# Will this change to a Trainium2 kernel pass its check?

The kernel runs 3 model parts in a row (pe, gru, lumina) on the 8 cores of one Trainium2 chip. It is written with Tile and Bass and kept as a source tree under src/, which a build step joins into one file. The check builds it, runs it in the instruction-level simulator with the race detector on, and compares the outputs with a reference. The source before the change passes.

## The change

~~~diff
--- a/src/pe/first.py
+++ b/src/pe/first.py
@@ -51,8 +51,9 @@
     def product(self, n, which, line=None):
         for part in project.product(self.k, self.p, n, which, line):
             part()
+    def turn_values(self, n, at, free):
+        project.turn_values(self.k, self.p, n, at, free)
     def values(self, n, line):
-        project.turn_values(self.k, self.p, n, (self.k.act, self.tables[2]))
         project.values(self.k, self.p, n, line)
     def spread(self, *which):
         sb, c = self.k.sb, CHUNKS[LOCAL]
@@ -87,10 +88,10 @@
         k.pool.chain(k.nc.gpsimd.memset(k.sb.pe_xo[rows, 1], 0.0))
     f.sums(0, 0, 1)
     f.root(0)
+    f.sums(1, 0)
+    f.scale(0)
     warm(k, project.BANK_SPARE, 3)
     f.early()
-    f.sums(1, 0)
-    f.scale(0)
     f.turn(0)
     f.sums(1, 1)
     f.root(1)
@@ -123,40 +124,49 @@
     f.summed(0, K, k.act)
     f.summed(0, Q, k.dve)
     f.table(1)
+    warm(k, BANKS_TILE[norm.OWN][0], 8)
     f.ready(1)
     f.product(1, K)
     f.product(1, Q)
     f.angled(1, K)
     f.summed(1, K, k.act)
+    f.ready(2)
+    f.product(2, K)
     f.angled(1, Q)
-    f.product(1, V, k.dve)
-    f.summed(1, Q, k.dve)
+    f.summed(1, Q, k.act)
+    f.angled(2, K)
     f.blank(8, 9)
     consts.load_minus(k, loads.minus)
     vectors.load_late(k, loads.late)
-    f.ready(2)
-    f.product(2, K)
     p = f.p
+    part = project.product(k, p, 1, V, k.dve, 4)
+    part[0]()
+    part[1]()
+    f.summed(2, K, k.act)
+    s = attention.begin(k, p, f.n)
+    for i in (2, 3):
+        s.early(k, 1)
+        part[i]()
     calls = lambda which, bank, free: project.product(k, p, 2, which, None, 4, bank, free)
     part = calls(Q, project.BANKS_PRODUCT[V], lambda: p.raw[1, V])
-    s = attention.begin(k, p, f.n)
+    f.turn_values(0, 0, (k.act, f.tables[2]))
     for i in range(2):
         s.early(k, 1)
         part[i]()
-    f.angled(2, K)
-    part[2]()
-    part[3]()
-    f.summed(2, K, k.act)
-    loads.minus.done(k.pe)
-    s.early(k, 2)
+    f.turn_values(1, 256, (k.act, f.tables[2]))
     f.values(0, k.act)
     f.values(1, k.act)
-    f.angled(2, Q)
+    loads.minus.done(k.pe)
     def queries():
         k.pe.after(*p.values[2])
         f.summed(2, Q, k.act, project.BANK_SPARE)
-    p.beside = (*calls(V, project.BANK_SPARE, lambda: p.values[1]), lambda: None)
-    p.late = (lambda: f.values(2, k.act), lambda: None, queries)
+    def last_values():
+        f.angled(2, Q)
+        f.turn_values(2, 0, p.values[1])
+        f.values(2, k.act)
+    part = (*part[2:], *calls(V, project.BANK_SPARE, lambda: p.values[1]))
+    p.beside = (part[0], lambda: [part[1](), part[2]()], part[3], part[4], part[5])
+    p.late = (lambda: None, last_values, lambda: None, queries)
     p.vectors = f.vectors
     return p, s
 
--- a/src/pe/project.py
+++ b/src/pe/project.py
@@ -74,21 +74,20 @@
     outs = [(slice(64 * h, 64 * h + 64), dst[0:64, h, t0 : t0 + cols], line) for h in range(2)]
     bank = BANKS_TURN[which] if bank is None else bank
     s.turns[n, which] = rope.add(k, s.read[n, which][1], bank, cols, sb.pe_t1[:, which, 0:cols], sb.pe_t2[:, which, 0:cols], outs)
-def turn_values(k, s, n, free):
-    _, _, _, cols, _, _ = CHUNKS[ORDER[n]]
-    ps = k.sb.bank_bf(BANK_SPARE)[:, 0:cols]
+def turn_values(k, s, n, at, free):
+    cols = CHUNKS[ORDER[n]][3]
+    ps = k.sb.bank_bf(BANK_SPARE)[:, at : at + cols]
     k.pe.after(*free)
     k.pe.after(*s.raw[n, V])
-    k.pe.after(*s.values.get(n - 1, (k.act, 0)))
-    for at in range(0, cols, P):
-        inst = k.nc.tensor.transpose(ps[:, at : at + P], raw(k, n, V)[:, at : at + P], k.sb.k_ident[:, :])
-    s.turned[n] = k.pe.mark(inst)
-    s.read[n, V] = k.pe, s.turned[n]
+    for t in range(0, cols, P):
+        inst = k.nc.tensor.transpose(ps[:, t : t + P], raw(k, n, V)[:, t : t + P], k.sb.k_ident[:, :])
+    s.turned[n] = ps, k.pe.mark(inst)
+    s.read[n, V] = k.pe, k.pe.n
 def values(k, s, n, line):
     _, _, t0, cols, _, _ = CHUNKS[ORDER[n]]
-    tiles = slice(t0 // P, (t0 + cols) // P)
-    src = k.sb.bank_bf(BANK_SPARE)[:, 0:cols].rearrange("p (t h e) -> p t h e", h=2, e=64)
+    tiles, ps, mark = slice(t0 // P, (t0 + cols) // P), s.turned[n][0], max(mark for _, mark in s.turned.values())
+    src = ps.rearrange("p (t h e) -> p t h e", h=2, e=64)
     dst = k.sb.pe_va[:, tiles].rearrange("p t (q e) -> p t q e", e=64)[:, :, 0:4:3]
-    line.after(k.pe, s.turned[n])
+    line.after(k.pe, mark)
     s.values[n] = line, line.mark((k.nc.scalar.copy if line is k.act else k.nc.vector.tensor_copy)(dst, src))
 
~~~

## Review

The diff reorders tensor work in first.py and gives turn_values a method of its own in first.py, apart from values; in project.py it changes the columns and waits of the two functions. This look asks how src/pe/first.py defines its sums, scale, early, turn, ready, product, angled, summed and values steps before the change.

~~~text
$ cat -n src/pe/first.py | sed -n '1,80p'
1	from src.common import banks, consts, rope, tables, vectors
2	from src.common.warm import warm
3	from src.lumina import mod
4	from src.pe import attention, norm, project
5	from src.pe.config import CHUNKS, GATHERED, LOCAL, ORDER, by_block
6	from src.pe.project import K, Q, V
7	IDLE = (4, 2, 1)
8	BANKS_TILE = banks.of("tile")[:2], banks.of("tile")[2:3], banks.of("tile")[3:]
9	def blank(k, i):
10	    sb, j, h = k.sb, i // 2 % 2, i % 2
11	    cols = slice(640 * j, 640 * j + 640)
12	    part, value = ((sb.pe_qa[64:128, h, cols], 0.0), (sb.pe_ka[64:128, h, cols], 1.0), (sb.pe_va[:, 5 * h : 5 * h + 5, 64:192], 1.0))[i // 4]
13	    k.pool.after(k.pool, k.pool.n)
14	    return k.pool.chain(k.nc.gpsimd.memset(part, value))
15	def gathered(table, cols):
16	    src, out = cols.rearrange("p (t i c h) -> p i c h t", t=8, i=8, c=8), []
17	    for i in GATHERED:
18	        first, blocks, at, n, _, _ = CHUNKS[i]
19	        dst = table[:, at : at + n].rearrange("p (c i h t) -> p i c h t", c=8, i=blocks, t=8)
20	        out.append((dst, src[:, first : first + blocks]))
21	    return out
22	class First:
23	    def __init__(self, k, loads):
24	        self.k, self.loads, self.n, self.p = k, loads, norm.Norm(), project.Chunks()
25	        self.angles, self.fold, self.make, self.tables = rope.Tables(k.sb.pe_angx, project.BANK_SPARE), project.Fold(), {}, {}
26	    def sums(self, t, *halves):
27	        norm.sums(self.k, self.n, t, self.loads.x[t], halves)
28	    def root(self, t):
29	        norm.root(self.k, self.n, t)
30	    def blank(self, *parts):
31	        for i in parts:
32	            self.p.blank = blank(self.k, i)
33	    def scale(self, t):
34	        norm.scale(self.k, self.n, t)
35	    def turn(self, t):
36	        norm.turn(self.k, self.n, t, BANKS_TILE[t], project.BANK_SPARE, IDLE[t])
37	    def send(self):
38	        norm.send(self.k, self.n, BANKS_TILE[norm.OWN])
39	    def keep(self, t):
40	        norm.keep(self.k, self.n, t, BANKS_TILE[t])
41	    def early(self):
42	        self.vector = vectors.turn_early(self.k, self.loads.early, project.BANKS_PRODUCT[V])
43	    def bias(self):
44	        project.fold_bias(self.k, self.fold, self.loads.qkv, self.vector)
45	    def gain(self):
46	        project.fold_gain(self.k, self.fold, self.vector)
47	    def ready(self, n):
48	        for pair in self.fold.scaled:
49	            self.k.pe.after(*pair)
50	        norm.ready(self.k, self.n, self.k.pe, ORDER[n])
51	    def product(self, n, which, line=None):
52	        for part in project.product(self.k, self.p, n, which, line):
53	            part()
54	    def values(self, n, line):
55	        project.turn_values(self.k, self.p, n, (self.k.act, self.tables[2]))
56	        project.values(self.k, self.p, n, line)
57	    def spread(self, *which):
58	        sb, c = self.k.sb, CHUNKS[LOCAL]
59	        tables = (sb.pe_cosT, sb.pe_sinT)
60	        self.loads.angles.done(self.k.pool)
61	        if which:
62	            jobs = [(sb.pe_angn[:, a], lambda cols, a=a: gathered(tables[a], cols)) for a in which]
63	        else:
64	            jobs = [(sb.pe_angn2[:, a], lambda cols, a=a: [(by_block(tables[a], c), cols.rearrange("p (i c b) -> p i c b", c=8, b=16))]) for a in range(2)]
65	        self.make[which] = self.angles.spread(self.k, jobs)
66	    def table(self, *which):
67	        mark = self.make[which]()
68	        for n in (1, 2) if which else (0,):
69	            self.tables[n] = mark
70	    def angled(self, n, which):
71	        project.angled(self.k, self.p, n, self.tables[n], which)
72	    def summed(self, n, which, line, bank=None):
73	        project.summed(self.k, self.p, n, which, line, bank)
74	    def vectors(self):
75	        k = self.k
76	        self.p.turns[2, Q].hold(k.pe)
77	        k.cols = vectors.turn(k, self.loads.late, project.BANK_SPARE)
78	    def condition(self):
79	        k = self.k
80	        k.pe.after(k.dve, self.vector)
~~~

The First class methods are shown: values called turn_values then values, and vectors turns on BANK_SPARE. This look asks for the order of the steps in the remainder of src/pe/first.py.

~~~text
$ cat -n src/pe/first.py | sed -n '78,157p'
78	    def condition(self):
79	        k = self.k
80	        k.pe.after(k.dve, self.vector)
81	        k.silu = mod.condition(k, self.loads.cond, project.BANKS_PRODUCT[V])
82	        tables.use(k, tables.ATTENTION)
83	def run(k, loads):
84	    f = First(k, loads)
85	    loads.consts.done(k.pe)
86	    for rows in (slice(32, 64), slice(64, 128)):
87	        k.pool.chain(k.nc.gpsimd.memset(k.sb.pe_xo[rows, 1], 0.0))
88	    f.sums(0, 0, 1)
89	    f.root(0)
90	    warm(k, project.BANK_SPARE, 3)
91	    f.early()
92	    f.sums(1, 0)
93	    f.scale(0)
94	    f.turn(0)
95	    f.sums(1, 1)
96	    f.root(1)
97	    f.send()
98	    f.sums(2, 0, 1)
99	    f.root(2)
100	    f.condition()
101	    f.scale(1)
102	    f.turn(1)
103	    f.keep(1)
104	    f.scale(2)
105	    f.turn(2)
106	    f.keep(2)
107	    f.bias()
108	    f.gain()
109	    f.blank(0, 1)
110	    f.spread()
111	    warm(k, project.BANK_SPARE, 3)
112	    f.table()
113	    f.spread(0)
114	    f.ready(0)
115	    f.product(0, K)
116	    f.product(0, Q)
117	    f.angled(0, K)
118	    f.table(0)
119	    f.product(0, V, k.dve)
120	    f.angled(0, Q)
121	    f.spread(1)
122	    f.blank(2, 3, 4, 5, 6, 7)
123	    f.summed(0, K, k.act)
124	    f.summed(0, Q, k.dve)
125	    f.table(1)
126	    f.ready(1)
127	    f.product(1, K)
128	    f.product(1, Q)
129	    f.angled(1, K)
130	    f.summed(1, K, k.act)
131	    f.angled(1, Q)
132	    f.product(1, V, k.dve)
133	    f.summed(1, Q, k.dve)
134	    f.blank(8, 9)
135	    consts.load_minus(k, loads.minus)
136	    vectors.load_late(k, loads.late)
137	    f.ready(2)
138	    f.product(2, K)
139	    p = f.p
140	    calls = lambda which, bank, free: project.product(k, p, 2, which, None, 4, bank, free)
141	    part = calls(Q, project.BANKS_PRODUCT[V], lambda: p.raw[1, V])
142	    s = attention.begin(k, p, f.n)
143	    for i in range(2):
144	        s.early(k, 1)
145	        part[i]()
146	    f.angled(2, K)
147	    part[2]()
148	    part[3]()
149	    f.summed(2, K, k.act)
150	    loads.minus.done(k.pe)
151	    s.early(k, 2)
152	    f.values(0, k.act)
153	    f.values(1, k.act)
154	    f.angled(2, Q)
155	    def queries():
156	        k.pe.after(*p.values[2])
157	        f.summed(2, Q, k.act, project.BANK_SPARE)
~~~

The First methods forward to project, norm and vectors. This look asks which banks, waits and marks src/pe/project.py uses for product, angled, summed and the start of turn_values.

~~~text
$ cat -n src/pe/project.py | sed -n '1,80p'
1	from src.common import banks, rope
2	from src.common.names import ACT, P
3	from src.pe import norm
4	from src.pe.config import CHUNKS, KC, ORDER
5	Q, K, V = range(3)
6	BANKS_PRODUCT, BANKS_TURN, BANK_SPARE = [banks.of(n) for n in ("q", "k", "v")], banks.of("pair"), banks.of("spare")
7	BY_ACT = (0, 1)
8	class Fold:
9	    scaled, columns = (), 0
10	def fold_bias(k, f, weights, early):
11	    nc, sb = k.nc, k.sb
12	    weights.done(k.pe)
13	    k.pe.after(k.dve, early)
14	    ps = sb.bank(BANKS_PRODUCT[Q])
15	    for i in range(3):
16	        for c in range(KC):
17	            nc.tensor.matmul(ps[:, i : i + 1], lhsT=sb.w_qkv[:, i, c], rhs=sb.v_ba[:, c : c + 1], start=(c == 0), stop=False)
18	        inst = nc.tensor.matmul(ps[:, i : i + 1], lhsT=sb.v_bqkv[:, i], rhs=sb.k_ones[0:1, 0:1], start=False, stop=True)
19	    f.columns = k.pe.mark(inst)
20	def fold_gain(k, f, early):
21	    nc, sb = k.nc, k.sb
22	    for line in (k.act, k.dve):
23	        line.after(k.pe, f.columns)
24	        line.after(k.dve, early)
25	    nc.vector.tensor_copy(sb.v_cqk[:, :], sb.bank(BANKS_PRODUCT[Q])[:, 0:3])
26	    for c in range(KC):
27	        w, gain = sb.w_qkv[:, :, c], sb.v_gaf[:, c : c + 1]
28	        if c in BY_ACT:
29	            by_act = nc.scalar.activation(out=w, in_=w, func=ACT.Copy, scale=gain)
30	        else:
31	            by_dve = nc.vector.tensor_scalar_mul(w, w, gain)
32	    f.scaled = (k.act, k.act.mark(by_act)), (k.dve, k.dve.mark(by_dve))
33	class Chunks:
34	    def __init__(self):
35	        self.raw, self.read, self.turns, self.turned, self.values = {}, {}, {}, {}, {}
36	def raw(k, n, which):
37	    cols = CHUNKS[ORDER[n]][3]
38	    return (k.sb.pe_vb[:, n % 2] if which == V else k.sb.pe_qb[:, n % 2, which])[:, 0:cols]
39	def product(k, s, n, which, line=None, parts=1, bank=None, free=None):
40	    nc, sb, i, each = k.nc, k.sb, ORDER[n], KC // parts
41	    ps = sb.bank(BANKS_PRODUCT[which] if bank is None else bank)[:, 0 : CHUNKS[i][3]]
42	    def part(first):
43	        if n and not first:
44	            k.pe.after(*(free() if free else s.raw[n - 1, which]))
45	        for c in range(first, first + each):
46	            inst = nc.tensor.matmul(ps, lhsT=sb.w_qkv[:, which, c], rhs=norm.columns(k, i, c), start=(c == 0), stop=(c == KC - 1))
47	        if first + each == KC:
48	            out(inst)
49	    def out(inst):
50	        copier, dst, bias = line or k.act, raw(k, n, which), sb.v_cqk[:, which : which + 1]
51	        copier.after(k.pe, k.pe.mark(inst))
52	        copier.after(*s.read.get((n - 2, which), (k.act, 0)))
53	        if copier is k.act:
54	            inst = nc.scalar.activation(out=dst, in_=ps, func=ACT.Identity, bias=bias, scale=1.0)
55	        else:
56	            inst = nc.vector.tensor_scalar_add(dst, ps, bias)
57	        s.raw[n, which] = copier, copier.mark(inst)
58	    return [lambda at=at: part(at) for at in range(0, KC, each)]
59	def angled(k, s, n, tables, which):
60	    sb = k.sb
61	    _, _, t0, cols, _, _ = CHUNKS[ORDER[n]]
62	    before = s.turns.get((n - 1, which))
63	    k.dve.after(k.act, tables)
64	    s.read[n, which] = k.dve, rope.products(
65	        k, raw(k, n, which), s.raw[n, which], sb.pe_cosT[:, t0 : t0 + cols], sb.pe_sinT[:, t0 : t0 + cols],
66	        sb.pe_t1[:, which, 0:cols], sb.pe_t2[:, which, 0:cols], before.turned if before else None,
67	    )
68	def summed(k, s, n, which, line, bank=None):
69	    sb = k.sb
70	    _, _, t0, cols, _, _ = CHUNKS[ORDER[n]]
71	    dst, before = (sb.pe_qa, sb.pe_ka)[which], s.turns.get((n - 1, which))
72	    if before:
73	        before.hold(k.pe)
74	    outs = [(slice(64 * h, 64 * h + 64), dst[0:64, h, t0 : t0 + cols], line) for h in range(2)]
75	    bank = BANKS_TURN[which] if bank is None else bank
76	    s.turns[n, which] = rope.add(k, s.read[n, which][1], bank, cols, sb.pe_t1[:, which, 0:cols], sb.pe_t2[:, which, 0:cols], outs)
77	def turn_values(k, s, n, free):
78	    _, _, _, cols, _, _ = CHUNKS[ORDER[n]]
79	    ps = k.sb.bank_bf(BANK_SPARE)[:, 0:cols]
80	    k.pe.after(*free)
~~~

Lines 36 to 80 show raw slots alternating by n % 2, and the first part of a product with n above 0 waiting on free or s.raw. The use of p.beside and p.late decides the order on the tensor engine. This look asks how early in src/pe/attention.py is written.

~~~text
$ cat -n src/pe/attention.py | sed -n '1,80p'
1	from src.common import banks, softmax
2	from src.common.names import AXIS, P
3	from src.pe.config import CHUNKS, ORDER, SCALE, TILES
4	PIECES = ((0, 512), (512, 768))
5	BANKS_NARROW, BANKS_WIDE, BANKS_FIRST = banks.of("max")[:1], banks.of("max")[1:2], banks.of("max_first")[::2]
6	BANKS_SCORE, BANKS_OUT, BANKS_EARLY = banks.of("score"), banks.of("out"), banks.of("tile")[:2]
7	JOBS = [(j, h) for j in range(len(CHUNKS)) for h in range(2)]
8	WAIT, SPARE = 0, 15
9	EARLY = 1
10	LATER = (1, 3)
11	class State:
12	    def __init__(self, k, p):
13	        self.p = p
14	        self.narrow, self.wide, self.wide_first = (softmax.Pass(slots) for slots in (BANKS_NARROW, BANKS_WIDE, BANKS_FIRST))
15	        self.score_ring, self.early_ring = softmax.Pass(BANKS_SCORE), softmax.Pass(BANKS_EARLY)
16	        self.rows, self.scored, self.weighed, self.inverse, self.divided = {}, {}, {}, {}, {}
17	        self.first, self.maxes, row = [], [], None
18	        for i, job in enumerate(JOBS):
19	            first, second, finish = max_units(k, self, job, i < EARLY)
20	            self.first += first if i < EARLY else []
21	            units = second if i < EARLY else [unit for pair in zip(first, second) for unit in pair]
22	            at = 0 if i == 1 else 2
23	            self.maxes += [*units[:at], *([row] if row else []), *units[at:]]
24	            row = finish
25	        self.maxes += [lambda: None, row]
26	    def early(self, k, count):
27	        for _ in range(count):
28	            self.first.pop(0)()
29	def max_units(k, s, job, early):
30	    sb, nc = k.sb, k.nc
31	    j, h = job
32	    _, _, t0, n, _, _ = CHUNKS[j]
33	    tiles = n // P
34	    m, marks = sb.pe_m1[:, h, 0:tiles], []
35	    def unit(t, i):
36	        k0, width = PIECES[i]
37	        if (t, i) == (0, 0):
38	            s.p.turns[ORDER.index(j), 0].hold(k.pe)
39	        ring = ((s.early_ring if early else s.narrow), (s.wide if s.score_ring.count else s.wide_first))[i]
40	        softmax.max_unit(k, ring, sb.pe_qa[:, h, t0 + t * P : t0 + (t + 1) * P], sb.pe_ka[:, h], k0, width, sb.pe_m2[:, h, t, i : i + 1])
41	        if (t, i) == (tiles - 1, 1):
42	            k.dve.after(*ring.read[ring.count - 1])
43	            marks.append(k.dve.mark(nc.vector.reduce_max(out=m, in_=sb.pe_m2[:, h, 0:tiles], axis=AXIS.X)))
44	    def finish():
45	        s.rows[job] = k.act, softmax.max_rows(k, m, marks[0], tiles, s.narrow, sb.pe_qa[64:65, h, t0 : t0 + n], k.act)
46	    return [lambda t=t: unit(t, 0) for t in range(tiles)], [lambda t=t: unit(t, 1) for t in range(tiles)], finish
47	def units_of(job):
48	    tiles = 512 // CHUNKS[job[0]][3]
49	    return [(job, t, tiles) for t in range(0, TILES, tiles)]
50	def score(k, s, job, t, tiles):
51	    sb, (j, h) = k.sb, job
52	    _, _, t0, n, _, _ = CHUNKS[j]
53	    probs = (sb.pe_PT0, sb.pe_PT1)[h]
54	    if t == 0:
55	        k.pe.after(*s.rows[job])
56	    free = (k.pe, s.weighed.get((j - 1, h, t + tiles - 1)))
57	    keys = [sb.pe_ka[:, h, u * P : (u + 1) * P] for u in range(t, t + tiles)]
58	    s.scored[job, t] = softmax.score_unit(k, s.score_ring, sb.pe_qa[:, h, t0 : t0 + n], keys, n, SCALE, probs[:, t : t + tiles, 0:n], free)
59	def value(k, s, job, t, tiles):
60	    sb, (j, h) = k.sb, job
61	    n = CHUNKS[j][3]
62	    probs = (sb.pe_PT0, sb.pe_PT1)[h]
63	    if t == 0:
64	        k.pe.after(k.dve, s.divided.get((j - 1, h)))
65	    for u in range(t, t + tiles):
66	        s.weighed[j, h, u] = softmax.value_unit(k, sb.bank(BANKS_OUT[h])[:, 0:n], sb.pe_va[:, u, h * P : h * P + P], probs[:, u, 0:n], s.scored[job, t], u == 0, u == TILES - 1)
67	def invert(k, s, job):
68	    sb, (j, h) = k.sb, job
69	    n = CHUNKS[j][3]
70	    mine, sums = softmax.halves(h == 1)
71	    k.act.after(k.pe, s.weighed[j, h, TILES - 1])
72	    k.act.after(k.dve, s.divided.get((j - 1, h)))
73	    k.act.chain(softmax.log(k, sb.pe_ln[mine, 0:n], sb.bank(BANKS_OUT[h])[sums, 0:n]))
74	    s.inverse[job] = k.act.mark(softmax.inverse(k, sb.pe_rl[mine, 0:n], sb.pe_ln[mine, 0:n]))
75	def divide(k, s, job):
76	    sb, (j, h) = k.sb, job
77	    _, _, _, n, each, own = CHUNKS[j]
78	    mine = softmax.halves(h == 1)[0]
79	    src = sb.bank(BANKS_OUT[h])[mine, 0:n].rearrange("p (c w) -> p c w", w=each)
80	    rec = sb.pe_rl[mine, 0:n].rearrange("p (c w) -> p c w", w=each)
~~~

attention.early runs max units on the early ring at BANKS_EARLY, and the closure unit in max_units, at tile 0 and piece 0, makes PE wait for the Q turn of chunk j. This look asks which waits and which banks rope.products, rope.add, turned and hold use in src/common/rope.py.

~~~text
$ cat -n src/common/rope.py | sed -n '1,80p'
1	from src.common.names import P
2	class Tables:
3	    def __init__(self, wide, bank):
4	        self.wide, self.bank, self.turned, self.copied = wide, bank, 0, 0
5	    def spread(self, k, jobs):
6	        nc, at = k.nc, 0
7	        k.pool.after(k.pe, self.turned)
8	        for angles, _ in jobs:
9	            n = angles.shape[1]
10	            src = angles.unsqueeze(3).broadcast_to([P, n, 32, 2])
11	            for half in range(2):
12	                spread = k.pool.mark(nc.gpsimd.tensor_copy(self.wide[:, at : at + n, half], src))
13	            at += n
14	        return lambda: self.turn(k, jobs, spread)
15	    def turn(self, k, jobs, spread):
16	        nc, sb, at = k.nc, k.sb, 0
17	        k.pe.after(k.pool, spread)
18	        k.pe.after(k.act, self.copied)
19	        ps, todo = sb.bank_bf(self.bank), []
20	        for angles, copies in jobs:
21	            n = angles.shape[1]
22	            for t in range(at, at + n):
23	                src = self.wide[:, t].rearrange("p h i two -> p (h i two)")
24	                inst = nc.tensor.transpose(ps[:, t * P : (t + 1) * P], src, sb.k_ident[:, :])
25	            todo += copies(ps[:, at * P : (at + n) * P])
26	            at += n
27	        self.turned = k.pe.mark(inst)
28	        k.act.after(k.pe, self.turned)
29	        for dst, src in todo:
30	            self.copied = k.act.mark(nc.scalar.copy(dst, src))
31	        return self.copied
32	class Turn:
33	    def __init__(self, raw, turned, read):
34	        self.raw, self.turned, self.read = raw, turned, read
35	    def hold(self, line):
36	        for pair in self.read:
37	            line.after(*pair)
38	def products(k, raw, raw_mark, cos, sin, t1, t2, free):
39	    k.dve.after(*raw_mark)
40	    k.dve.after(k.pe, free)
41	    k.nc.vector.tensor_mul(t1, raw, cos)
42	    return k.dve.mark(k.nc.vector.tensor_mul(t2, raw, sin))
43	def add(k, mark, bank, n, t1, t2, outs):
44	    nc, sb = k.nc, k.sb
45	    ps = sb.bank(bank)[:, 0:n]
46	    k.pe.after(k.dve, mark)
47	    nc.tensor.matmul(ps, lhsT=sb.k_ident[:, :], rhs=t1, start=True, stop=False)
48	    turned = k.pe.mark(nc.tensor.matmul(ps, lhsT=sb.k_turn[:, :], rhs=t2, start=False, stop=True))
49	    read = []
50	    for rows, dst, line in outs:
51	        line.after(k.pe, turned)
52	        read.append((line, line.mark((nc.scalar.copy if line is k.act else nc.vector.tensor_copy)(dst, ps[rows]))))
53	    return Turn(mark, turned, read)
~~~

This look asks where p.beside and p.late run in the rest of src/pe/attention.py.

~~~text
$ cat -n src/pe/attention.py | sed -n '80,150p'
80	    rec = sb.pe_rl[mine, 0:n].rearrange("p (c w) -> p c w", w=each)
81	    k.dve.after(k.act, s.inverse[job])
82	    s.divided[job] = k.dve.mark(k.nc.vector.tensor_mul(sb.pe_mix[mine, :, own : own + each], src, rec))
83	    if h == 1:
84	        k.pool.after(k.dve, s.divided[job])
85	        k.x.scatter(f"mix{j}", sb.pe_mixall[:, :, own : own + each], sb.pe_mix[:, :, own : own + each])
86	        if j < 2:
87	            k.x.arrived(k.pool, f"mix{j}")
88	def begin(k, p, n):
89	    for which in range(2):
90	        p.turns[1, which].hold(k.pe)
91	    k.pe.after(k.pool, p.blank)
92	    for pair in n.copied.values():
93	        k.pe.after(*pair)
94	    return State(k, p)
95	def run(k, p, s, behind_projections, after_maxes):
96	    for n in (0, 2):
97	        p.turns[n, 1].hold(k.pe)
98	    for n, which in ((1, 0), (2, 1)):
99	        k.pe.after(*p.raw[n, which])
100	    k.pe.after(*s.early_ring.read[s.early_ring.count - 1])
101	    maxes = s.maxes
102	    units = [unit for job in JOBS for unit in units_of(job)]
103	    later, last = {}, []
104	    for call in p.beside:
105	        maxes.pop(0)()
106	        call()
107	    k.pe.after(*s.wide_first.read[s.wide_first.count - 1])
108	    beside = len(maxes)
109	    for i in range(len(units) + 2 + LATER[-1]):
110	        if i < len(units):
111	            score(k, s, *units[i])
112	        if i < len(p.late):
113	            p.late[i]()
114	        if i == len(p.late):
115	            p.vectors()
116	            behind_projections()
117	        while maxes and len(maxes) > beside - (i + 1 - WAIT) * beside / (len(units) - SPARE - WAIT):
118	            maxes.pop(0)()
119	            if not maxes:
120	                last = after_maxes()
121	        if last:
122	            last.pop(0)()
123	        if 2 <= i < len(units) + 2:
124	            job, t, tiles = units[i - 2]
125	            k.pe.after(*p.values[(1, 1, 1, 1, 2, 2, 2, 2, 0, 0)[t]])
126	            value(k, s, job, t, tiles)
127	            if t + tiles == TILES:
128	                later[i + LATER[0]] = lambda job=job: invert(k, s, job)
129	                later[i + LATER[1]] = lambda job=job: divide(k, s, job)
130	        if i in later:
131	            later[i]()
132	    return s
~~~

This look asks which bank numbers the names q, k, v, pair, spare, tile, max, max_first, score and out map to in src/common/banks.py.

~~~text
$ cat -n src/common/banks.py | sed -n '1,60p'
1	from src.common.stages import STAGES
2	ROWS = (
3	    ("tile", (0, 1, 4, 5), "start", "qkv", ()),
4	    ("q", (2,), "start", "qkv", ()),
5	    ("k", (3,), "start", "qkv", ()),
6	    ("pair", (4, 5), "start", "qkv", ("tile",)),
7	    ("v", (6,), "start", "qkv", ()),
8	    ("spare", (7,), "start", "qkv", ()),
9	    ("max", (0, 1, 2), "att", "att", ()),
10	    ("max_first", (1, 2, 3, 4), "att", "att", ("max",)),
11	    ("score", (3, 4, 5), "att", "att", ("max_first",)),
12	    ("out", (6, 7), "att", "att", ()),
13	    ("own", (1, 2), "att", "att", ("max", "max_first")),
14	    ("mod", (0,), "att", "att", ("max",)),
15	    ("wo", (0, 1, 2, 3), "wo", "wo", ()),
16	    ("norm_b", (0, 1), "wo", "wo", ("wo",)),
17	    ("wo_b", (6,), "wo", "wo", ()),
18	    ("norm", (4, 5), "wo", "wo", ()),
19	    ("warm_wo", (3,), "wo", "wo", ("wo",)),
20	    ("up", (0, 1, 2, 3, 6, 7, 4, 5), "up", "up", ()),
21	    ("down", (0, 1, 2, 3), "down", "down", ()),
22	    ("rows0", (4, 7), "gru_out", "gru_out", ()),
23	    ("gate_rx", (0, 1), "gru", "gru", ()),
24	    ("gate_z", (2, 3), "gru", "gru", ()),
25	    ("gate_h", (4,), "gru", "gru", ()),
26	    ("state", (5, 6), "down", "gru", ()),
27	    ("warm_gru", (7,), "gru", "gru", ()),
28	    ("shift", (7, 3), "gru", "gru", ("gate_z", "warm_gru")),
29	    ("angles", (1,), "gru", "gru", ("gate_rx",)),
30	    ("late", (1, 3), "gru", "gru_out", ("gate_rx", "gate_z", "shift", "angles")),
31	    ("norm_x", (0, 2), "gru_out", "l_in", ()),
32	    ("rows1_late", (5,), "gru_out", "l_in", ()),
33	    ("down_last", (5,), "l_in", "l_in", ("rows1_late",)),
34	    ("warm_in", (3,), "l_in", "l_in", ()),
35	    ("pack", (0, 1, 2), "l_qkv", "l_qkv", ()),
36	    ("mean", (3, 4), "l_qkv", "l_qkv", ()),
37	    ("rows0_last", (5,), "l_qkv", "l_qkv", ()),
38	    ("l_v", (6, 7), "l_qkv", "l_qkv", ()),
39	    ("l_score", (0, 1, 2), "l_att", "l_att", ()),
40	    ("l_max", (3, 4, 5), "l_att", "l_att", ()),
41	    ("l_out", (3, 4, 5), "l_att", "l_att", ("l_max",)),
42	    ("l_row", (6, 7), "l_att", "l_att", ()),
43	    ("warm_att", (7,), "l_att", "l_att", ("l_row",)),
44	    ("early", (7,), "l_att", "l_att", ("l_row", "warm_att")),
45	    ("part", (0, 1, 2, 6), "l_wo", "l_wo", ()),
46	    ("sum", (7, 0), "l_wo", "l_wo", ("part",)),
47	    ("rows1_early", (2,), "l_wo", "l_wo", ("part",)),
48	    ("l_norm", (3, 4), "l_wo", "l_wo", ()),
49	    ("warm_wo2", (5,), "l_wo", "l_wo", ()),
50	    ("gate", (0, 2), "l_ff", "l_ff", ()),
51	    ("gated", (1, 6), "l_ff", "l_ff", ()),
52	    ("part2", (3, 4, 5, 7), "l_down", "l_down", ()),
53	    ("sum2", (0, 6), "l_down", "l_down", ()),
54	    ("rows2", (1, 2), "l_down", "l_down", ()),
55	)
56	def checked(rows):
57	    stage, table = STAGES.index, {}
58	    for i, (name, banks, first, last, _) in enumerate(rows):
59	        for other, others, a, b, _ in rows[:i]:
60	            meet = stage(first) <= stage(b) and stage(a) <= stage(last) and set(banks) & set(others)
~~~

Banks are tile 0, 1, 4, 5, q 2, k 3, v 6, spare 7, and out is 6, 7. This look asks which chunks, widths and orders src/pe/config.py gives, as they decide the column offsets 0 and 256 of the turned values.

~~~text
$ cat -n src/pe/config.py | sed -n '1,60p'
1	from src.common.names import CORES, P
2	TOKENS, WIDTH, HIDDEN = 1280, 1024, 4096
3	KC = WIDTH // P
4	TILES = TOKENS // P
5	OWN = TOKENS // CORES
6	EPS = 1e-5
7	SCALE = 0.125
8	CHUNKS = ((0, 4, 0, 512, 64, 0), (4, 4, 512, 512, 64, 64), (8, 2, 1024, 256, 32, 128))
9	GATHERED, LOCAL = (0, 1), 2
10	ORDER = (LOCAL, *GATHERED)
11	def by_block(ap, chunk):
12	    _, blocks, at, n, _, _ = chunk
13	    return ap[:, at : at + n].rearrange("p (c i b) -> p i c b", c=CORES, i=blocks)
~~~

This look asks what norm.sums, root, scale and turn do and which waits each holds, since scale(0) and sums(1, 0) now stand before warm and early.

~~~text
$ cat -n src/pe/norm.py | sed -n '1,80p'
1	from src.common import consts
2	from src.common.names import ALU, CORES, P
3	from src.common.warm import warm
4	from src.pe.config import CHUNKS, EPS, GATHERED, KC, LOCAL
5	OWN, LAST = 0, (1, 2)
6	class Norm:
7	    def __init__(self):
8	        self.sums, self.stats, self.roots, self.rows, self.turned, self.copied = {}, {}, {}, {}, {}, {}
9	def rows_of(k, t):
10	    return k.sb.pe_x[:, t - 1] if t else k.sb.pe_xo[:, 0]
11	def sums(k, s, t, x_batch, halves):
12	    x_batch.done(k.dve)
13	    for half in halves:
14	        s.sums[t] = k.dve.mark(k.nc.vector.bn_stats(k.sb.v_st[:, t, half], rows_of(k, t)[:, 512 * half : 512 * half + 512]))
15	def root(k, s, t):
16	    nc, sb, rs = k.nc, k.sb, k.sb.v_rs[:, t : t + 1]
17	    k.dve.after(k.dve, s.sums[t])
18	    s.stats[t] = k.dve.mark(nc.vector.bn_aggr(sb.v_mv[:, t], sb.v_st[:, t].rearrange("p a b -> p (a b)")))
19	    k.pool.after(k.dve, s.stats[t])
20	    k.pool.chain(nc.gpsimd.tensor_scalar_add(rs, sb.v_mv[:, t, 1:2], EPS))
21	    s.roots[t] = k.pool.mark(consts.inverse_root(k, rs, 1))
22	def scale(k, s, t):
23	    nc, sb = k.nc, k.sb
24	    k.dve.after(k.pool, s.roots[t])
25	    k.dve.after(k.dve, s.stats[t])
26	    s.rows[t] = k.dve.mark(
27	        nc.vector.tensor_scalar(out=sb.pe_hn[:, t], in0=rows_of(k, t), scalar1=sb.v_mv[:, t, 0:1], scalar2=sb.v_rs[:, t : t + 1], op0=ALU.subtract, op1=ALU.mult)
28	    )
29	def turn(k, s, t, banks, spare, idle):
30	    warm(k, spare, idle)
31	    k.pe.after(k.dve, s.rows[t])
32	    for i, ps in enumerate(turned(k, banks)):
33	        for c in range(ps.shape[1]):
34	            chunk = i * ps.shape[1] + c
35	            inst = k.nc.tensor.transpose(ps[:, c], k.sb.pe_hn[:, t, chunk:1024:KC], k.sb.k_ident[:, :])
36	        s.turned[t, i] = k.pe.mark(inst)
37	def turned(k, banks):
38	    each = KC // len(banks)
39	    return [k.sb.bank_bf(bank)[:, 0 : each * P].rearrange("p (k t) -> p k t", k=each) for bank in banks]
40	def send(k, s, banks):
41	    nc, hs, half = k.nc, k.sb.pe_hs, KC // 2
42	    for i, (line, copy, ps) in enumerate(zip((k.act, k.dve), (nc.scalar.copy, nc.vector.tensor_copy), turned(k, banks))):
43	        line.after(k.pe, s.turned[OWN, i])
44	        dst = hs[:, half * i : half * i + half].rearrange("p k (i b) -> p k i b", b=16)
45	        s.copied[OWN, i] = line, line.mark(copy(dst, ps.rearrange("p k (b i) -> p k i b", i=8)))
46	        k.pool.after(*s.copied[OWN, i])
47	    k.x.gather("h", k.sb.pe_hT[:, :, :, :].rearrange("p r k t -> p r (k t)"), hs[:, :, :].rearrange("p k t -> p (k t)"))
48	def keep(k, s, t, banks):
49	    _, blocks, _, _, _, _ = CHUNKS[LOCAL]
50	    dst = k.sb.pe_hT2[:, :, :].rearrange("p k (c i b) -> p k i c b", c=CORES, i=blocks)[:, :, t - LAST[0]]
51	    k.act.after(k.pe, s.turned[t, 0])
52	    s.copied[t] = k.act, k.act.mark(k.nc.scalar.copy(dst, turned(k, banks)[0].rearrange("p k (c b) -> p k c b", b=16)))
53	def columns(k, i, c):
54	    own, n = CHUNKS[i][5], CHUNKS[i][4]
55	    return k.sb.pe_hT[:, :, c, own : own + n] if i in GATHERED else k.sb.pe_hT2[:, c]
56	def ready(k, s, line, i):
57	    if i in GATHERED:
58	        k.x.arrived(line, "h")
59	    for t in () if i in GATHERED else LAST:
60	        line.after(*s.copied[t])
~~~

This look asks what warm writes and which waits it carries, as a warm call of eight rounds now lands on a tile bank.

~~~text
$ cat -n src/common/warm.py | sed -n '1,40p'
1	def warm(k, bank, count):
2	    rhs = k.sb.k_mats[:, :, :].rearrange("p a b -> p (a b)")
3	    for _ in range(count):
4	        k.nc.tensor.matmul(k.sb.bank(bank), lhsT=k.sb.k_ident[:, :], rhs=rhs, start=True, stop=True)
~~~

This look asks how the softmax ring of src/common/softmax.py waits for its slots in max_unit and score_unit.

~~~text
$ cat -n src/common/softmax.py | sed -n '1,80p'
1	from src.common.names import ACT, AXIS, P
2	class Pass:
3	    def __init__(self, banks):
4	        self.banks, self.count, self.written, self.read = banks, 0, {}, {}
5	    def take(self, k):
6	        u = self.count
7	        self.count += 1
8	        if u >= len(self.banks):
9	            k.pe.after(*self.read[u - len(self.banks)])
10	        return u, self.banks[u % len(self.banks)]
11	def max_unit(k, ring, q, keys, k0, n, out):
12	    nc = k.nc
13	    u, bank = ring.take(k)
14	    ps = k.sb.bank(bank, -(-n // 512))
15	    for at in range(0, n, 512):
16	        m = min(512, n - at)
17	        inst = nc.tensor.matmul(ps[:, at : at + m], lhsT=q, rhs=keys[:, k0 + at : k0 + at + m], start=True, stop=True)
18	    ring.written[u] = k.pe.mark(inst)
19	    k.dve.after(k.pe, ring.written[u])
20	    ring.read[u] = (k.dve, k.dve.mark(nc.vector.reduce_max(out=out, in_=ps[:, 0:n], axis=AXIS.X)))
21	def max_rows(k, m, mark, count, ring, q_row, copier):
22	    nc = k.nc
23	    u, bank = ring.take(k)
24	    ps = k.sb.bank(bank)[64:65, 0 : count * P]
25	    k.pe.after(k.dve, mark)
26	    for i in range(count):
27	        inst = nc.tensor.matmul(ps[:, i * P : (i + 1) * P], lhsT=m[:, i : i + 1], rhs=k.sb.k_minus[:, :], start=True, stop=True)
28	    ring.written[u] = k.pe.mark(inst)
29	    copier.after(k.pe, ring.written[u])
30	    copy = nc.scalar.copy if copier is k.act else nc.vector.tensor_copy
31	    ring.read[u] = (copier, copier.mark(copy(q_row, ps)))
32	    return ring.read[u][1]
33	def score_unit(k, ring, q, keys, n, scale, probs, probs_free):
34	    nc = k.nc
35	    u, bank = ring.take(k)
36	    ps = k.sb.bank(bank)[:, 0 : len(keys) * n].rearrange("p (t n) -> p t n", n=n)
37	    for t, tile in enumerate(keys):
38	        inst = nc.tensor.matmul(ps[:, t], lhsT=tile, rhs=q, start=True, stop=True)
39	    ring.written[u] = k.pe.mark(inst)
40	    k.act.after(k.pe, ring.written[u])
41	    k.act.after(*probs_free)
42	    ring.read[u] = (k.act, k.act.mark(nc.scalar.activation(out=probs, in_=ps, func=ACT.Exp, scale=scale)))
43	    return ring.read[u][1]
44	def value_unit(k, out, values, probs, probs_mark, first, last):
45	    k.pe.after(k.act, probs_mark)
46	    return k.pe.mark(k.nc.tensor.matmul(out, lhsT=values, rhs=probs, start=first, stop=last))
47	def halves(odd):
48	    return (slice(64, 128), slice(0, 64)) if odd else (slice(0, 64), slice(64, 128))
49	def log(k, out, sums):
50	    return k.nc.scalar.activation(out=out, in_=sums, func=ACT.Ln)
51	def inverse(k, out, logs):
52	    return k.nc.scalar.activation(out=out, in_=logs, func=ACT.Exp, scale=-1.0)
~~~

warm carries no waits; max_unit makes PE wait through ring.take once the ring is full, and DVE for the PE mark. The hazards are bank 0 under warm, bank 7 and the raw slots. The detector's PE-only rule is left open. Does the check on the changed kernel pass?

## Verdict

1. Changed: scale(0) precedes warm and early; bank 0 gets eight warm matmuls; V of chunk 0 and 1 turns into columns 0:256 and 256:768 of bank 7; chunk 2 work moves into beside and late.
2. Bank 0: send's act copy is emitted before the act mark that rope.py line 18 makes PE wait for in table(0) and table(1). Warm follows. PE alone then writes it in early units; the detector's PE-only rule was not read, though warm already rewrites one bank without waits.
3. Bank 7: turns wait on tables[2] and raw. values waits on the largest turned mark, so act does not read beside PE writes. The V product waits on values[1], the last turn on raw[2, V], queries on values[2].
4. Bank 6: Q of chunk 2 waits on raw[1, V]; its act copy precedes the score exponentials that value_unit waits on.
5. Slots: raw[2, V] waits on read[0, V]; raw[2, K] and raw[2, Q] wait on DVE reads; t1 and t2 wait on turned.
6. Order: these waits name marks already emitted, so they form no cycle. turns[2, Q] exists at loop step 3, before readers such as vectors at loop step 4 and a max unit at loop step 7. The bank 7 conflict weighs most, and point 3 above closes it.

Forecast: passes.

## The check

~~~text
tile_stack_pe_gru_lumina.py: 48 modules, 2316 lines
Relative error of output 0 in the simulator: 2.944e-03
Relative error of output 1 in the simulator: 4.073e-03
Relative error of output 2 in the simulator: 4.555e-03
1 passed
~~~

## What the pass rests on

The changed kernel passed, so the answer to the last question is yes. The choice falls on the largest turned mark in project.values, since turn_values(1) writes bank 7 while values(0) could read it. Does the check report a conflict when values waits on its own chunk's mark?

In project.values the maximum over s.turned makes act wait for the turns of both chunks before it reads bank 7. With the own mark alone, values(0) reads columns 0:256 once chunk 0 is turned, while PE may still write columns 256:768 for chunk 1. The bytes differ, but one of two cases of PsumBankConflict is unordered accesses of two different engines to the same PSUM bank in the same 32-partition quadrant, reads included and whether or not the bytes overlap. turn_values(1) waits for tables[2] and raw[1, V], not for values(0), so the race detector should raise that conflict.

~~~diff
--- a/src/pe/project.py
+++ b/src/pe/project.py
@@ -85,7 +85,7 @@
     s.read[n, V] = k.pe, k.pe.n
 def values(k, s, n, line):
     _, _, t0, cols, _, _ = CHUNKS[ORDER[n]]
-    tiles, ps, mark = slice(t0 // P, (t0 + cols) // P), s.turned[n][0], max(mark for _, mark in s.turned.values())
+    tiles, (ps, mark) = slice(t0 // P, (t0 + cols) // P), s.turned[n]
     src = ps.rearrange("p (t h e) -> p t h e", h=2, e=64)
     dst = k.sb.pe_va[:, tiles].rearrange("p t (q e) -> p t q e", e=64)[:, :, 0:4:3]
     line.after(k.pe, mark)
~~~

The build should succeed and the run should stop with a data race, likely named PsumBankConflict, on bank 7 between the act copy of values(0) and the PE transposes of turn_values(1).

~~~text
tile_stack_pe_gru_lumina.py: 48 modules, 2316 lines
E   concourse.bass_interp.WorkerRaceCondition: Worker process crashed during simulation: 1 (exit code 1), 2 (exit code 1), 3 (exit code 1), 4 (exit code 1), 5 (exit code 1), 6 (exit code 1), 7 (exit code 1), 8 (exit code 1)
E   Worker 1 raised bass_rust.PsumBankConflict: PSUM bank conflict (core 0): PE WRITE(psum_banks) and the earlier Activation READ(psum_banks) both use PSUM bank 7, partitions 0-31, and nothing orders them: the earlier instruction is Activation instruction #33 and engine PE is only synchronized with Activation instructions through #30. Two engines may not access one 2048-byte PSUM bank within the same 32-partition quadrant at the same time, reads included and whether or not their bytes overlap (here partitions 0-127 on Activation and 0-127 on PE): the bank is one single-ported RAM per partition and the hardware does not arbitrate. On trn2 the NEFF runs to completion and NRT reports TRAINIUM_NC_ERROR_TYPE_PSUM_COLLISION (NRT_EXEC_COMPLETED_WITH_ERR, code 1004), a colliding read can return corrupted data and a colliding Activation or DVE write is mostly dropped; measured for every pairing of a PE write, an Activation read or write and a DVE read or write in one block, clean across quadrants and across banks. Order the two with a semaphore wait, or put them on different banks. (neuron-cc
E   Prior Instruction I-1064 : ACT TensorCopy wait:S[line_pe]>=25 out=[dt.bfloat16@timed_kernel/pe_va_130_set+2048:[[2560, 128], [256, 2], [192, 2], [1, 64]]] in=[dt.bfloat16@psum_banks_set+7168:[[8192, 128], [1, 256]]]  update:S[line_act]++1 layer=timed_kernel
E   Current Instruction I-1059 :  PE Matmult out=[dt.bfloat16@psum_banks_set+7424:[[8192, 128], [1, 128]]] in=[dt.bfloat16@timed_kernel/k_mats_94_set:[[512, 128], [1, 128]], dt.bfloat16@timed_kernel/pe_vb_122_set+512:[[1024, 128], [1, 128]]] start_tensor_calc=True stop_tensor_calc=True is_transpose=True tile_size=(128, 128) tile_position=(0, 0)  layer=timed_kernel
E   Prior READ AP: PhysicalAccessPattern(ap=[[8192, 128], [1, 256]], offset=7168, dtype=dt.bfloat16, dynamic_ap_info=None, memref='psum_banks', memsetref='psum_banks_set', shape_register=None, bass_ap=None)
E   Current WRITE AP: PhysicalAccessPattern(ap=[[8192, 128], [1, 128]], offset=7424, dtype=dt.bfloat16, dynamic_ap_info=None, memref='psum_banks', memsetref='psum_banks_set', shape_register=None, bass_ap=None)
E   Prior Instruction Traceback:
E     File "test_sim_stack_pe_gru_lumina.py", line 1161, in test_tile_stack_pe_gru_lumina
E       _rtest()
E     File "test_sim_stack_pe_gru_lumina.py", line 867, in test_tile_stack_pe_gru_lumina
E       _ret = tile_stack_pe_gru_lumina_kernel(tc, ins, outs)
E     File "src/main.py:35, in tile_stack_pe_gru_lumina_kernel
E       schedule__run(k)
E     File "src/schedule.py:15, in schedule__run
E       schedule__stages(k)
E     File "src/schedule.py:21, in schedule__stages
E       y, last_product, entry, angles = pe_layer__run(k)
E     File "src/pe/layer.py:27, in pe_layer__run
E       projected, s = pe_first__run(k, loads)
E     File "src/pe/first.py:157, in pe_first__run
E       f.values(0, k.act)
E     File "src/pe/first.py:57, in values
E       pe_project__values(self.k, self.p, n, line)
E     File "src/pe/project.py:92, in pe_project__values
E       s.values[n] = line, line.mark((k.nc.scalar.copy if line is k.act else k.nc.vector.tensor_copy)(dst, src))
E   Current Instruction Traceback:
E     File "test_sim_stack_pe_gru_lumina.py", line 1161, in test_tile_stack_pe_gru_lumina
E       _rtest()
E     File "test_sim_stack_pe_gru_lumina.py", line 867, in test_tile_stack_pe_gru_lumina
E       _ret = tile_stack_pe_gru_lumina_kernel(tc, ins, outs)
E     File "src/main.py:35, in tile_stack_pe_gru_lumina_kernel
E       schedule__run(k)
E     File "src/schedule.py:15, in schedule__run
E       schedule__stages(k)
E     File "src/schedule.py:21, in schedule__stages
E       y, last_product, entry, angles = pe_layer__run(k)
E     File "src/pe/layer.py:27, in pe_layer__run
E       projected, s = pe_first__run(k, loads)
E     File "src/pe/first.py:156, in pe_first__run
E       f.turn_values(1, 256, (k.act, f.tables[2]))
...
E       pe_project__turn_values(self.k, self.p, n, at, free)
E     File "src/pe/project.py:83, in pe_project__turn_values
E       inst = k.nc.tensor.transpose(ps[:, t : t + common_names__P], pe_project__raw(k, n, pe_project__V)[:, t : t + common_names__P], k.sb.k_ident[:, :])
E   (The other workers' errors are in this exception's `raised`, and on stderr.)
1 failed
~~~

## Why

In the changed src/pe/project.py, values makes act wait on line_pe for the largest turned mark, so the copy of values(0) reads bank 7 only after turn_values(1) has written columns 256:768 there. The changed kernel passed; with the own mark alone, worker 1 raised PsumBankConflict, naming the act copy of values(0) and a PE transpose of turn_values(1), although their columns differ. The runs do not isolate the other orders, such as those around the eight warm matmuls on bank 0 or the moved chunk 2 work. To carry away: for the act copy of values(0) and the PE transposes of turn_values(1) in bank 7, the kernel held where PE waited for the copy (before the change) or act for the transposes (after it), and failed where neither wait stood.

Read before the verdict: src/pe/first.py:1-80, src/pe/first.py:78-157, src/pe/project.py:1-80, src/pe/attention.py:1-80, src/common/rope.py:1-80, src/pe/attention.py:80-150, src/common/banks.py:1-60, src/pe/config.py:1-60, src/pe/norm.py:1-80, src/common/warm.py:1-40, src/common/softmax.py:1-80.
